# Will this change to a Trainium2 kernel pass its check?

The kernel runs 3 model parts in a row (siglip, confl, internlm) on the 8 cores of one Trainium2 chip. It is written with Tile and Bass and kept as a source tree under src/, which a build step joins into one file. The check builds it, runs it in the instruction-level simulator with the race detector on, and compares the outputs with a reference. The source before the change passes.

## The change

~~~diff
--- a/src/common/consts.py
+++ b/src/common/consts.py
@@ -17,6 +17,7 @@
     v.wait_ge(s.con_pool, 1)
     v.drain()
     v.tensor_copy(a["ident32"][:, :], ident[:, :])
+    v.tensor_reduce(a["parity"][:, :], ident[:, :].rearrange("p (n z) -> p z n", z=2), AX.X, ALU.add)
     v.tensor_reduce(fold[:, :], ident[:, :].rearrange("p (g t) -> p t g", g=4), AX.X, ALU.add)
     v.tensor_copy(selg[:, :].rearrange("p (g t) -> p g t", g=4), ident[0:4, 0:4].unsqueeze(2).broadcast_to([4, 4, 32]))
     src = ident[:, :].rearrange("p (g u i) -> p g u i", g=4, u=2)[:, :, 1, :].unsqueeze(1).broadcast_to([128, 2, 4, 16])
--- a/src/common/own.py
+++ b/src/common/own.py
@@ -5,7 +5,7 @@
 ALU = mybir.AluOpType
 BANK = 5
 BIAS = (0, 1, 4, 5, 6, 7)
-DIRECT = ((3, 4), (2, 3, 4, 5))
+DIRECT = ((0, 3, 4), (0, 2, 3, 4, 5))
 HALVED = (2, 5)
 def place(a, h, k, W):
     return a.f32(BANK + h, W) if k in DIRECT[h] else a["xown"][:, h, 0:W]
--- a/src/common/plan.py
+++ b/src/common/plan.py
@@ -13,7 +13,7 @@
     return out
 def constants():
     yield chain(0, 2176, ("ident", BF, 128, 128), ("sel", BF, 128, 2, 32), ("gsum", F, 128, 128), ("selg", BF, 4, 128),
-                ("perm", BF, 128, 128), ("fold", F, 128, 32), ("ident32", F, 128, 128), ("junk", F, 128, 8), ("ones", F, 128, 1))
+                ("perm", BF, 128, 128), ("fold", F, 128, 32), ("ident32", F, 128, 128), ("junk", F, 128, 8), ("ones", F, 128, 1), ("parity", F, 128, 2))
     yield chain(208352, 208896, ("ones1", F, 1, 128), ("eps", F, 1, 2, 2))
     yield chain(2176, 11072, ("biasA", BF, 128, 9), ("gainA", F, 128, 9), ("vecS", F, 128, 64),
                 ("vecC", F, 128, 64), ("taps", F, 128, 17), ("brow", BF, 4, 8, 288), ("qkvb", F, 128, 6))
@@ -40,14 +40,14 @@
     yield chain(68288, 70336, ("inverse", BF, 128, 3, 128))
     yield chain(67776, 86272, ("it1", F, 128, 256), ("it2", F, 128, 128), ("rot", F, 128, 128), ("prod", F, 128, 256), ("vT", BF, 128, 128),
                 ("vN", BF, 128, 128), ("qI", BF, 128, 128, 2), ("sT", F, 128, 256), ("im", F, 128, 6), ("isum", F, 128, 10),
-                ("iP", F, 128, 2, 128), ("iPb", BF, 128, 2, 128), ("idiag", BF, 128, 2, 128), ("iPT", BF, 128, 128, 2), ("mixI", BF, 128, 2, 128), ("y2o", BF, 128, 256),
+                ("iP", F, 128, 2, 128), ("iPz", BF, 128, 2, 2, 2, 64), ("idiag", BF, 128, 2, 128), ("iPT", BF, 128, 2, 64, 2, 2), ("irm", F, 128, 2, 2), ("mixI", BF, 128, 2, 128), ("y2o", BF, 128, 256),
                 ("rms1", F, 128, 1), ("rms", F, 128, 1), ("rscale", F, 128, 1))
 def weights():
     yield chain(86272, 94464, ("normS", BF, 128, 2, 288), ("normL", BF, 128, 10, 256))
     yield chain(94880, 128480, ("sw_qkv", BF, 128, 3, 9, 144), ("sw_o", BF, 128, 2, 1152), ("sw_up", BF, 128, 9, 538), ("sw_down", BF, 128, 5, 1152))
-    yield chain(94464, 102656, ("v0", BF, 128, 32, 128))
-    yield chain(102656, 110848, ("v1", BF, 128, 32, 128))
-    yield chain(112096, 128480, ("v2", BF, 128, 32, 128), ("v3", BF, 128, 32, 128))
+    yield chain(94464, 102656, ("v0", BF, 128, 16, 2, 128))
+    yield chain(102656, 110848, ("v1", BF, 128, 16, 2, 128))
+    yield chain(112096, 128480, ("v2", BF, 128, 16, 2, 128), ("v3", BF, 128, 16, 2, 128))
     yield chain(128480, 175584, ("cw_f1up", BF, 128, 8, 512), ("cw_f1down", BF, 128, 4, 1024), ("cw_qkv", BF, 128, 3, 8, 128), ("cw_o", BF, 128, 1, 1024),
                 ("cw_pw1", BF, 128, 2, 8, 128), ("cw_pw2", BF, 128, 1, 1024), ("cw_f2up", BF, 128, 8, 512), ("cw_f2down", BF, 128, 4, 1024))
     yield chain(128480, 144864, ("iw_q", BF, 128, 16, 256), ("iw_k", BF, 128, 16, 128), ("iw_v", BF, 128, 16, 128))
--- a/src/common/sems.py
+++ b/src/common/sems.py
@@ -3,7 +3,7 @@
 vec_in1 vec_in2 vec_in3 qk_pe qk_dve qk_act v_pe
 v_act v_dve res_pe h1_act h1_dve vec_in cst_dve vec_pe vec_dve rot_pe rot_dve
 rot_act tab_pe tab_dve norm_in row_in glu_pe glu_act glu_dve cv_pe cv_dve cv_tr
-cv_act sent sent0 il_rms norm_in2 y2_pe y2_act kt_pe kt_act il_pe il_dve il_act il_sq fold_dve il_fold
+cv_act sent sent0 il_rms il_rm il_pt norm_in2 y2_pe y2_act kt_pe kt_act il_pe il_dve il_act il_sq fold_dve il_fold
 fold_pe fold_w fold_k hand_pe y_dve""".split()
 HALVES = ["own_pe", "own_dve", "own_act", "res_in"]
 REMOTE = ["gat0", "gat1", "sct00", "sct01", "sct10", "sct11", "conv", "yout0", "yout1", "yout2", "last", "free", "hello", "rms"]
--- a/src/confl/chain.py
+++ b/src/confl/chain.py
@@ -6,7 +6,7 @@
     own.total(nc, a, s, h, k, W)
     own.update(nc, a, s, h, k, W, factor)
 def handover(nc, a, s, h, k, Ws):
-    v, t, x, y, ps = nc.vector, nc.tensor, a["xown"][:, h, :], a[f"y0_{h}"], a.f32(own.BANK + h, Ws)
+    v, t, x, y, ps, new = nc.vector, nc.tensor, a["xown"][:, h, :], a[f"y0_{h}"], a.f32(own.BANK + h, Ws), a.f32(7, W)
     own.seed(nc, a, s, h, k, Ws)
     own.total(nc, a, s, h, k, Ws)
     v.drain()
@@ -14,10 +14,10 @@
     v.tensor_tensor(y[:, :], ps, x[:, 0:Ws], own.ALU.add).then_inc(s.y_dve, 1)
     t.wait_ge(s.y_dve, h + 1)
     for g, lo, n, src, first in MOVES:
-        t.matmul(ps[32 * g : 32 * g + 32, lo : lo + n], a["ident"][:, 32 * src : 32 * src + 32], y[:, first : first + n], start=True, stop=True, skip_group_check=True)
-    own.epsilon(nc, a, h, k, False).then_inc(s.hand_pe, 1)
+        i = t.matmul(new[32 * g : 32 * g + 32, lo : lo + n], a["ident"][:, 32 * src : 32 * src + 32], y[:, first : first + n], start=True, stop=True, skip_group_check=True)
+    i.then_inc(s.hand_pe, 1)
     v.wait_ge(s.hand_pe, h + 1)
-    v.tensor_copy(x[:, 0:W], ps[:, 0:W])
+    v.tensor_copy(x[:, 0:W], new)
     v.drain()
     own.rows(nc, a, s, h, x[:, 0:W])
 def norm(a, n):
--- a/src/internlm/mix.py
+++ b/src/internlm/mix.py
@@ -20,16 +20,20 @@
 def values(nc, a, s, stream):
     t, n = nc.tensor, B // 2
     t.wait_ge(s.il_dve, 6)
-    t.wait_ge(s.il_act, 3)
+    t.wait_ge(s.il_act, 6)
+    weights = a["iPT"][:, :, :, :, :].rearrange("p g n x z -> p n x z g")
     for half, bank in enumerate(BANKS):
         ps, mine = a.f32(bank, 2 * n), slice(half * n, half * n + n)
         out = ps.rearrange("p (g b) -> p b g", g=2)
         t.matmul(ps.rearrange("p (g b) -> p g b", g=2), a["vN"][:, :], a["idiag"][:, :, mine], start=True, stop=False, skip_group_check=True)
-        for b in range(B)[mine]:
+        for b in range(half * n, half * n + n, 2):
             part, c = divmod(b, plan.VB)
-            if b % plan.KB == 0 and b // plan.KB in plan.VAL:
-                t.wait_ge(*stream.at(plan.VAL[b // plan.KB]))
-            x = t.matmul(out[:, b - half * n, :], a[f"v{part}"][:, c, :], a["iPT"][:, b, :], start=False, stop=b % n == n - 1, skip_group_check=True)
+            if b % plan.KB == 0:
+                for which in (0, 100):
+                    t.wait_ge(*stream.at(plan.VAL[b // plan.KB] + which))
+            for i in range(2):
+                last = b % n == n - 2 and i == 1
+                x = t.matmul(out[:, b % n : b % n + 2, :], a[f"v{part}"][:, c // 2, i, :], weights[:, b // 2, i, :, :], start=False, stop=last, skip_group_check=True)
         x.then_inc(s.il_pe, 1)
         nc.vector.wait_ge(s.il_pe, 10 + half)
         nc.vector.tensor_copy(a["mixI"][:, :, mine], ps.rearrange("p (g b) -> p g b", g=2)).then_inc(s.il_dve, 1)
--- a/src/internlm/plan.py
+++ b/src/internlm/plan.py
@@ -1,5 +1,5 @@
 KEY = range(40, 48)
-VAL = {first: 50 + first for first in range(7)}
+VAL = range(50, 58)
 W = range(60, 66)
 WO = 66
 KB, KQ, VB = 16, 8, 32
@@ -12,11 +12,13 @@
     src = ins["internlm_k_past"].rearrange("(c b) k (q r) e -> c (b k q) (r e)", b=KB, q=KQ)
     for c in chunks:
         stream.load(eng, KEY[c], a["kTc"][:, KB * c : KB * c + KB, :].rearrange("p b e -> p (b e)"), src[c, :, :])
-def values(eng, a, stream, ins, first, end):
-    src = ins["internlm_v_past"].rearrange("b k s e -> s (b k) e")
-    c, lo = divmod(KB * first, VB)
-    n = KB * (end - first)
-    stream.load(eng, VAL[first], a[f"v{c}"][:, lo : lo + n, :], src[:, KB * first : KB * end, :])
+def values(eng, a, stream, ins, chunks):
+    for c in chunks:
+        src = ins["internlm_v_past"][KB * c : KB * c + KB].rearrange("(n z) k (p x) e -> z p (n k) (x e)", z=2, x=2)
+        part, lo = divmod(KB * c, VB)
+        for z in range(2):
+            out = a[f"v{part}"][64 * z : 64 * z + 64, lo // 2 : lo // 2 + KB // 2, :, :].rearrange("p n x e -> p n (x e)")
+            stream.load(eng, VAL[c] + 100 * (1 - z), out, src[z])
 def weights(eng, a, stream, ins):
     for i, n in enumerate("qkv"):
         for t in range(2):
--- a/src/internlm/scores.py
+++ b/src/internlm/scores.py
@@ -58,18 +58,27 @@
     d.drain()
     d.reciprocal(t[:, 6:8], t[:, 4:6])
     d.drain()
-    for g in range(2):
-        x = d.tensor_scalar(a["iPb"][:, g, :], a["iP"][:, g, :], t[:, 6 + g : 7 + g], None, ALU.mult)
+    rm = a["irm"]
+    d.tensor_tensor(rm[:, :, :], t[:, 6:8].unsqueeze(1).broadcast_to([128, 2, 2]), a["parity"][:, :].unsqueeze(2).broadcast_to([128, 2, 2]), ALU.mult).then_inc(s.il_rm, 1)
+    d.drain()
+    sc.wait_ge(s.il_rm, 1)
+    for z in range(2):
+        p = a["iP"][:, :, :].rearrange("b g (p x) -> b g x p", x=2)
+        x = d.tensor_scalar(a["iPz"][:, 0, :, z, :], p[:, 0], rm[:, z, 0:1], None, ALU.mult)
+        y = sc.activation(a["iPz"][:, 1, :, z, :], p[:, 1], ACT.Copy, scale=rm[:, z, 1:2])
     x.then_inc(s.il_dve, 1)
+    y.then_inc(s.il_act, 1)
     d.tensor_scalar(t[:, 8:10], t[:, 2:4], r, None, ALU.mult)
     d.drain()
     for g in range(2):
         d.tensor_scalar(a["idiag"][:, g, :], a["ident"][:, :], t[:, 8 + g : 9 + g], t[:, 6 + g : 7 + g], ALU.mult, ALU.mult)
-    nc.tensor.wait_ge(s.il_dve, 5)
-    pt = a.b16(4, 256)
-    for g in range(2):
-        x = nc.tensor.transpose(pt[:, g * 128 : g * 128 + 128], a["iPb"][:, g, :], a["ident"][:, :])
-    x.then_inc(s.il_pe, 1)
-    d.wait_ge(s.il_pe, 9)
-    d.tensor_copy(a["iPT"][:, :, :], pt.rearrange("p (g b) -> p b g", g=2)).then_inc(s.il_dve, 1)
+    for g, (ready, bank, eng, done) in enumerate(((s.il_dve, 4, d, s.il_dve), (s.il_act, 6, sc, s.il_act))):
+        nc.tensor.wait_ge(ready, 5)
+        pt = a.b16(bank, 256)
+        for x in range(2):
+            i = nc.tensor.transpose(pt[:, x * 128 : x * 128 + 128], a["iPz"][:, g, x, :, :].rearrange("b z p -> b (z p)"), a["ident"][:, :])
+        i.then_inc(s.il_pt, 1)
+        eng.wait_ge(s.il_pt, g + 1)
+        src, out = pt.rearrange("p (x n z) -> p n x z", x=2, z=2), a["iPT"][:, g, :, :, :]
+        (eng.copy if g else eng.tensor_copy)(out, src).then_inc(done, 1)
 
--- a/src/prologue.py
+++ b/src/prologue.py
@@ -38,7 +38,7 @@
 def bulk(nc, a, s, stream, ins, rows, pid):
     wait = lambda sem, n: nc.sync.wait_ge(sem, ARRIVE * n)
     keys = lambda *r: iplan.keys(nc.sync, a, stream, ins, range(*r))
-    values = lambda *r: iplan.values(nc.sync, a, stream, ins, *r)
+    values = lambda *r: iplan.values(nc.sync, a, stream, ins, range(*r))
     wait(s.gat[1], 1)
     splan.load_rest(nc, a, s, stream, ins)
     cplan.load_first(nc, a, stream, ins)
@@ -59,7 +59,7 @@
     wait(s.gat[1], 4)
     cplan.load_gated(nc, a, s, ins, pid)
     iplan.weights(nc.sync, a, stream, ins)
-    values(0, 1)
+    values(2)
     wait(s.sct[1][1], 4)
     keys(6, 7)
     wait(s.gat[1], 5)
@@ -68,15 +68,14 @@
     wait(s.conv, 1)
     cplan.load_last(nc.sync, a, stream, ins, cplan.F2DOWN)
     wait(s.sct[1][1], 5)
+    values(2, 3)
+    wait(s.gat[0], 6)
+    values(3, 4)
+    wait(s.sct[1][1], 6)
+    values(4, 5)
+    wait(s.gat[1], 7)
     iplan.last(nc.sync, a, stream, ins)
-    wait(s.gat[0], 6)
-    values(1, 2)
-    wait(s.sct[1][1], 6)
-    for c in (2, 3, 4):
-        values(c, c + 1)
-    wait(s.gat[1], 7)
-    values(5, 6)
-    values(6, 8)
+    values(5, 8)
 def columns(nc, a, s, vs, vt, vc):
     ps = a.f32(7, vs.w)
     nc.tensor.wait_ge(s.col_act, 1)
--- a/src/schedule.py
+++ b/src/schedule.py
@@ -31,10 +31,12 @@
     warm(nc, a, 5, 4)
     schain.settle(nc, a, s, 0)
     own.launch(nc, a, s, 0, 0, 288)
+    own.save(nc, a, s, 0, 0, 288)
     schain.collect(nc, a, s, 1)
     warm(nc, a, 4, 4)
     schain.settle(nc, a, s, 1)
     own.launch(nc, a, s, 1, 0, 288)
+    own.save(nc, a, s, 1, 0, 288)
     warm(nc, a, 7, 4)
     up_bias = a["vecS"][:, vs.col["b_up"] : vs.col["b_up"] + 4], S("b_up_t")
     sff.up(nc, a, s, stream, 0, up_bias, {})
@@ -54,6 +56,7 @@
     nc.tensor.wait_ge(s.tab_dve, 3)
     key(0)
     nc.tensor.wait_ge(s.up_act, 14)
+    warm(nc, a, 9, 0)
     up1(1, {2: lambda: got(0, 2, 0.5), 3: lambda: go(0, 2, 1)})
     down1(1, {})
     nc.gpsimd.wait_ge(s.sct[1][1], ARRIVE * 3)
@@ -63,6 +66,7 @@
     got(1, 2, 0.5, True)
     go(1, 2, 1)
     nc.tensor.wait_ge(s.kt_act, 4)
+    warm(nc, a, 10, 0)
     cqkv.project(nc, a, s, stream, 0, 4, C1)
     out(1, 2)
     cqkv.rotate(nc, a, s, 0)
@@ -108,6 +112,7 @@
         for c in (5, 6) if h else ():
             key(c)
         keep(h, 4)
+    warm(nc, a, 7, 2)
     up2 = lambda j, h, hooks: ff.up(nc, a, s, stream, h, "f2", 18 + 4 * j, 6, C("b_f2up"), cplan.F2UP, hooks)
     down2 = lambda j, h, hooks, later=None: ff.down(nc, a, s, stream, h, "f2", 18 + 4 * j, (48 + 4 * j, 36 + 4 * j, 12), cplan.F2DOWN, hooks, later)
     for t in range(2):
~~~

## Review

The diff rewrites the tail of src/internlm/scores.py: it adds the semaphores il_rm and il_pt, makes the scalar engine write half of iPz, and uses PSUM banks 4 and 6. Which increments of il_dve, il_act and il_pe stand before the changed tail, and which accesses use banks 4 and 6?

~~~text
$ cat -n src/internlm/scores.py | sed -n '1,76p'
1	from concourse import mybir
2	from src.common import mlp
3	from src.common.exchange import ARRIVE
4	from src.internlm.config import B, SCALE
5	ALU = mybir.AluOpType
6	ACT = mybir.ActivationFunctionType
7	AX = mybir.AxisListType
8	LATE = 96
9	def cached(nc, a, s, hook):
10	    t, ps = nc.tensor, a.f32(2, 256)
11	    out = ps.rearrange("p (g b) -> p b g", g=2)
12	    for bank in (2, 3):
13	        mlp.free(nc, s, bank)
14	    t.wait_ge(s.il_dve, 2)
15	    for b in range(B):
16	        if b == LATE:
17	            t.wait_ge(s.il_dve, 3)
18	            for g in range(2):
19	                x = t.matmul(fresh(a)[:, g : g + 1], a["prod"][:, g * B : g * B + B], a["ones"][:, 0:1], start=True, stop=True, skip_group_check=True)
20	            x.then_inc(s.il_pe, 1)
21	        x = t.matmul(out[:, b, :], a["kTc"][:, b, :], a["qI"][:, b, :], start=b == 0, stop=b == B - 1, skip_group_check=True)
22	    x.then_inc(s.il_pe, 1)
23	    nc.scalar.wait_ge(s.il_pe, 6)
24	    nc.scalar.copy(a["sT"][:, :], ps).then_inc(s.il_act, 1)
25	    t.wait_ge(s.il_act, 1)
26	    t.transpose(a.b16(6, B), a["vT"][:, :], a["ident"][:, :]).then_inc(s.il_pe, 1)
27	    nc.scalar.wait_ge(s.il_pe, 7)
28	    nc.scalar.copy(a["vN"][:, :], a.b16(6, B)).then_inc(s.il_act, 1)
29	    t.wait_ge(s.il_act, 2)
30	    for g in range(2):
31	        x = t.transpose(a.f32(3, 256)[:, g * 128 : g * 128 + 128], a["sT"][:, g * 128 : g * 128 + 128], a["ident32"][:, :])
32	    x.then_inc(s.il_pe, 1)
33	    hook()
34	def fresh(a):
35	    return a.bank[1][:, 256:258]
36	def softmax(nc, a, s, gap):
37	    v, sc = a.f32(3, 256).rearrange("p (g s) -> p g s", g=2), nc.scalar
38	    d, m, t, r, scale = nc.vector, a["im"], a["isum"], a["rms"][:, 0:1], a["rscale"][:, 0:1]
39	    sn = m[:, 4:6]
40	    d.wait_ge(s.rms, ARRIVE)
41	    d.tensor_scalar(scale, r, SCALE, None, ALU.mult)
42	    d.wait_ge(s.il_pe, 5)
43	    d.tensor_scalar(sn, fresh(a), r, None, ALU.mult)
44	    d.wait_ge(s.il_pe, 8)
45	    d.tensor_reduce(m[:, 0:2], v, AX.X, ALU.max)
46	    d.drain()
47	    d.tensor_tensor(m[:, 0:2], m[:, 0:2], sn, ALU.max)
48	    d.drain()
49	    d.tensor_scalar(m[:, 2:4], m[:, 0:2], scale, -1.0, ALU.mult, ALU.mult).then_inc(s.il_dve, 1)
50	    sc.wait_ge(s.il_dve, 4)
51	    for g in range(2):
52	        sc.activation(a["iP"][:, g, :], v[:, g, :], ACT.Exp, bias=m[:, 2 + g : 3 + g], scale=scale, accum_out=t[:, g : g + 1])
53	        x = sc.activation(t[:, 2 + g : 3 + g], sn[:, g : g + 1], ACT.Exp, bias=m[:, 2 + g : 3 + g], scale=scale)
54	    x.then_inc(s.il_act, 1)
55	    gap()
56	    d.wait_ge(s.il_act, 4)
57	    d.tensor_tensor(t[:, 4:6], t[:, 0:2], t[:, 2:4], ALU.add)
58	    d.drain()
59	    d.reciprocal(t[:, 6:8], t[:, 4:6])
60	    d.drain()
61	    for g in range(2):
62	        x = d.tensor_scalar(a["iPb"][:, g, :], a["iP"][:, g, :], t[:, 6 + g : 7 + g], None, ALU.mult)
63	    x.then_inc(s.il_dve, 1)
64	    d.tensor_scalar(t[:, 8:10], t[:, 2:4], r, None, ALU.mult)
65	    d.drain()
66	    for g in range(2):
67	        d.tensor_scalar(a["idiag"][:, g, :], a["ident"][:, :], t[:, 8 + g : 9 + g], t[:, 6 + g : 7 + g], ALU.mult, ALU.mult)
68	    nc.tensor.wait_ge(s.il_dve, 5)
69	    pt = a.b16(4, 256)
70	    for g in range(2):
71	        x = nc.tensor.transpose(pt[:, g * 128 : g * 128 + 128], a["iPb"][:, g, :], a["ident"][:, :])
72	    x.then_inc(s.il_pe, 1)
73	    d.wait_ge(s.il_pe, 9)
74	    d.tensor_copy(a["iPT"][:, :, :], pt.rearrange("p (g b) -> p b g", g=2)).then_inc(s.il_dve, 1)
~~~

The printed tail shows il_pe reaching 6, 7 and 8 in cached if the waits match, and the ninth increment on line 72, which the change moves to il_pt. The mix.py hunk keeps its vector wait at 10 + half. Line 54 looks like the third il_act increment, yet line 56 waits for 4. Where over src/ do all increments and waits of il_pe, il_act and il_dve stand?

~~~text
$ grep -rnE 'il_(pe|act|dve|sq|rms|fold)\b' src
src/internlm/mix.py:22:    t.wait_ge(s.il_dve, 6)
src/internlm/mix.py:23:    t.wait_ge(s.il_act, 3)
src/internlm/mix.py:33:        x.then_inc(s.il_pe, 1)
src/internlm/mix.py:34:        nc.vector.wait_ge(s.il_pe, 10 + half)
src/internlm/mix.py:35:        nc.vector.tensor_copy(a["mixI"][:, :, mine], ps.rearrange("p (g b) -> p g b", g=2)).then_inc(s.il_dve, 1)
src/internlm/mix.py:37:    nc.gpsimd.wait_ge(s.il_dve, 8)
src/internlm/mix.py:49:    x.then_inc(s.il_pe, 1)
src/internlm/mix.py:50:    nc.vector.wait_ge(s.il_pe, 12)
src/internlm/mix.py:51:    nc.vector.tensor_copy(a["y2o"][:, :], ps).then_inc(s.il_dve, 1)
src/internlm/mix.py:52:    nc.gpsimd.wait_ge(s.il_dve, 9)
src/internlm/spread.py:10:    v.transpose(a["hsend1"][:, 0:256].rearrange("p (c t) -> p c t", c=8), y.rearrange("p (q c) -> p c q", c=8)).then_inc(s.il_dve, 1)
src/internlm/spread.py:11:    v.tensor_tensor_reduce(tmp, y, y, 1.0, 0.0, ALU.mult, ALU.add, a["mv"][:, 1, 0:1]).then_inc(s.il_sq, 1)
src/internlm/spread.py:13:    nc.gpsimd.wait_ge(s.il_dve, 1)
src/internlm/spread.py:15:    nc.gpsimd.wait_ge(s.il_rms, 1)
src/internlm/spread.py:18:    nc.tensor.wait_ge(s.il_sq, 1)
src/internlm/spread.py:19:    nc.tensor.matmul(a.f32(BANK, 1), a["gsum"][:, :], a["mv"][:, 1, 0:1], start=True, stop=True).then_inc(s.il_pe, 1)
src/internlm/spread.py:22:    v.wait_ge(s.il_pe, 1)
src/internlm/spread.py:26:    v.tensor_copy(a["rms1"][:, :], r).then_inc(s.il_rms, 1)
src/internlm/scores.py:14:    t.wait_ge(s.il_dve, 2)
src/internlm/scores.py:17:            t.wait_ge(s.il_dve, 3)
src/internlm/scores.py:20:            x.then_inc(s.il_pe, 1)
src/internlm/scores.py:22:    x.then_inc(s.il_pe, 1)
src/internlm/scores.py:23:    nc.scalar.wait_ge(s.il_pe, 6)
src/internlm/scores.py:24:    nc.scalar.copy(a["sT"][:, :], ps).then_inc(s.il_act, 1)
src/internlm/scores.py:25:    t.wait_ge(s.il_act, 1)
src/internlm/scores.py:26:    t.transpose(a.b16(6, B), a["vT"][:, :], a["ident"][:, :]).then_inc(s.il_pe, 1)
src/internlm/scores.py:27:    nc.scalar.wait_ge(s.il_pe, 7)
src/internlm/scores.py:28:    nc.scalar.copy(a["vN"][:, :], a.b16(6, B)).then_inc(s.il_act, 1)
src/internlm/scores.py:29:    t.wait_ge(s.il_act, 2)
src/internlm/scores.py:32:    x.then_inc(s.il_pe, 1)
src/internlm/scores.py:42:    d.wait_ge(s.il_pe, 5)
src/internlm/scores.py:44:    d.wait_ge(s.il_pe, 8)
src/internlm/scores.py:49:    d.tensor_scalar(m[:, 2:4], m[:, 0:2], scale, -1.0, ALU.mult, ALU.mult).then_inc(s.il_dve, 1)
src/internlm/scores.py:50:    sc.wait_ge(s.il_dve, 4)
src/internlm/scores.py:54:    x.then_inc(s.il_act, 1)
src/internlm/scores.py:56:    d.wait_ge(s.il_act, 4)
src/internlm/scores.py:63:    x.then_inc(s.il_dve, 1)
src/internlm/scores.py:68:    nc.tensor.wait_ge(s.il_dve, 5)
src/internlm/scores.py:72:    x.then_inc(s.il_pe, 1)
src/internlm/scores.py:73:    d.wait_ge(s.il_pe, 9)
(51 lines in all)
~~~

That list stopped at 40 of 51 lines and did not show the missing il_act increment, because files below src/internlm were cut off. spread.py:19 gives the first il_pe increment, and scores.py gives four before line 72. Which lines of src/internlm/qkv.py hold il_pe, il_act or il_dve, and does it bump il_act?

~~~text
$ grep -rnE 'il_(act|dve|pe)\b.*|def |a\["(iPT|iPb|iP|ones)"\]' src/internlm/qkv.py
9:def fold(nc, a, s, stream, gains, t):
22:def project(nc, a, s, arrived):
32:        m and x.then_inc(s.il_pe, 1)
33:    nc.scalar.wait_ge(s.il_pe, 4)
34:    nc.scalar.copy(a["vT"][:, :], a.f32(7, B)).then_inc(s.il_act, 1)
35:def angles(nc, a):
37:def turn(nc, a, ps, tmp, out):
43:def rotate(nc, a, s):
47:    v.wait_ge(s.il_pe, 2)
48:    turn(nc, a, by_group(a.f32(0, 2 * B)), by_group(a["it1"][:, :]), q).then_inc(s.il_dve, 1)
49:    v.wait_ge(s.il_pe, 3)
53:    v.tensor_tensor(by_group(a["prod"][:, :]), q, k, ALU.mult).then_inc(s.il_dve, 1)
~~~

qkv.py holds conditional il_pe increments on line 32, a wait for 4 on line 33, the missing il_act increment on line 34, and two il_dve increments on lines 48 and 53. Line 72's il_pe increment moves to il_pt, so the exact number decides whether the mix.py wait for 10 + half can end. How often does line 32 increment?

~~~text
$ cat -n src/internlm/qkv.py | sed -n '9,54p'
9	def fold(nc, a, s, stream, gains, t):
10	    v = nc.vector
11	    for i in range(3):
12	        v.wait_ge(*stream.at(plan.W[2 * i + t]))
13	    t and v.drain()
14	    for part in (a["iw_q"], a["iw_k"], a["iw_v"]):
15	        for c in range(K):
16	            w, g = part[:, c, :], gains[:, c : c + 1]
17	            if t:
18	                x = v.scalar_tensor_tensor(w, part[:, K + c, :], g, w, ALU.mult, ALU.add)
19	            else:
20	                x = v.tensor_scalar(w, w, g, None, ALU.mult)
21	    x.then_inc(s.il_fold, 1)
22	def project(nc, a, s, arrived):
23	    t = nc.tensor
24	    t.wait_ge(s.il_fold, 2)
25	    t.wait_ge(s.kt_act, 16)
26	    t.wait_ge(s.gat[1], ARRIVE * arrived)
27	    for m, (bank, lo) in enumerate(OUT):
28	        part, first = ((a["iw_q"], 0), (a["iw_q"], B), (a["iw_k"], 0), (a["iw_v"], 0))[m]
29	        for c in range(K):
30	            w = part[:, c, first : first + B]
31	            x = t.matmul(a.bank[bank][:, lo : lo + B], w, tokens.tile(a["hall1"], c, 1), start=c == 0, stop=c == K - 1)
32	        m and x.then_inc(s.il_pe, 1)
33	    nc.scalar.wait_ge(s.il_pe, 4)
34	    nc.scalar.copy(a["vT"][:, :], a.f32(7, B)).then_inc(s.il_act, 1)
35	def angles(nc, a):
36	    nc.vector.tensor_scalar(a["taps"][HALF[1], 16:17], a["taps"][HALF[1], 16:17], -1.0, None, ALU.mult)
37	def turn(nc, a, ps, tmp, out):
38	    v, cos, sin = nc.vector, a["taps"][:, 15:16], a["taps"][:, 16:17]
39	    for z in range(2):
40	        v.tensor_scalar(tmp[HALF[z], :], ps[HALF[1 - z], :], sin[HALF[1 - z], :], None, ALU.mult)
41	    v.drain()
42	    return v.scalar_tensor_tensor(out, ps, cos, tmp, ALU.mult, ALU.add)
43	def rotate(nc, a, s):
44	    v = nc.vector
45	    q = a["qI"][:, :, :].rearrange("p b g -> p g b")
46	    by_group = lambda t: t.rearrange("p (g b) -> p g b", g=2)
47	    v.wait_ge(s.il_pe, 2)
48	    turn(nc, a, by_group(a.f32(0, 2 * B)), by_group(a["it1"][:, :]), q).then_inc(s.il_dve, 1)
49	    v.wait_ge(s.il_pe, 3)
50	    turn(nc, a, a.f32(1, B), a["it2"][:, 0:B], a["rot"][:, :])
51	    v.drain()
52	    k = a["rot"][:, :].unsqueeze(1).broadcast_to([128, 2, B])
53	    v.tensor_tensor(by_group(a["prod"][:, :]), q, k, ALU.mult).then_inc(s.il_dve, 1)
~~~

Line 32 skips m = 0, so project adds three to il_pe if OUT holds four entries, as the four-tuple on line 28 suggests; with spread.py:19 that is four, and scores.py lines 20, 22, 26 and 32 make eight. After the change line 72's ninth is gone. In mix.py, named by the diff, what adds to il_pe after that, and what must PE wait for before line 49?

~~~text
$ cat -n src/internlm/mix.py | sed -n '1,60p'
1	from src.common import exchange, mlp, outputs
2	from src.common.exchange import ARRIVE
3	from src.common.warm import warm
4	from src.internlm import plan
5	from src.internlm.config import B
6	BANKS = (7, 4)
7	OUT = 0
8	def residual(nc, a, s):
9	    mlp.free(nc, s, 2)
10	    nc.tensor.wait_ge(s.y_dve, 3)
11	    nc.tensor.matmul(a.f32(2, 256), a["perm"][:, :], a["y1_1"][:, :], start=True, stop=True).then_inc(s.y2_pe, 1)
12	    nc.scalar.wait_ge(s.y2_pe, 1)
13	    nc.scalar.copy(a["y2"][:, :], a.f32(2, 256)).then_inc(s.y2_act, 1)
14	    s.pieces[2] = (s.y2_act, 1)
15	def columns(a):
16	    return a["recv1"][:, 0:1, 0:256]
17	def scatter(nc, a, s):
18	    nc.gpsimd.wait_ge(s.y2_act, 1)
19	    exchange.scatter(nc, s, columns(a), a["y2"][:, :].unsqueeze(1), s.free)
20	def values(nc, a, s, stream):
21	    t, n = nc.tensor, B // 2
22	    t.wait_ge(s.il_dve, 6)
23	    t.wait_ge(s.il_act, 3)
24	    for half, bank in enumerate(BANKS):
25	        ps, mine = a.f32(bank, 2 * n), slice(half * n, half * n + n)
26	        out = ps.rearrange("p (g b) -> p b g", g=2)
27	        t.matmul(ps.rearrange("p (g b) -> p g b", g=2), a["vN"][:, :], a["idiag"][:, :, mine], start=True, stop=False, skip_group_check=True)
28	        for b in range(B)[mine]:
29	            part, c = divmod(b, plan.VB)
30	            if b % plan.KB == 0 and b // plan.KB in plan.VAL:
31	                t.wait_ge(*stream.at(plan.VAL[b // plan.KB]))
32	            x = t.matmul(out[:, b - half * n, :], a[f"v{part}"][:, c, :], a["iPT"][:, b, :], start=False, stop=b % n == n - 1, skip_group_check=True)
33	        x.then_inc(s.il_pe, 1)
34	        nc.vector.wait_ge(s.il_pe, 10 + half)
35	        nc.vector.tensor_copy(a["mixI"][:, :, mine], ps.rearrange("p (g b) -> p g b", g=2)).then_inc(s.il_dve, 1)
36	def gather(nc, a, s):
37	    nc.gpsimd.wait_ge(s.il_dve, 8)
38	    exchange.gather(nc, s, a["hall0"][:, :, 0:256], a["mixI"][:, :, :].rearrange("p g b -> p (g b)"), s.gat[0])
39	def project(nc, a, s, stream, arrived):
40	    t, ps = nc.tensor, a.f32(OUT, 256)
41	    t.wait_ge(*stream.at(plan.WO))
42	    t.wait_ge(s.free, ARRIVE)
43	    t.matmul(ps, a["ident"][:, :], columns(a)[:, 0, :], start=True, stop=False, skip_group_check=True)
44	    warm(nc, a, 10, 1)
45	    t.wait_ge(s.gat[0], ARRIVE * arrived)
46	    for k in range(16):
47	        r, g = divmod(k, 2)
48	        x = t.matmul(ps, a["hall0"][:, r, g * 128 : g * 128 + 128], a["iw_o"][:, k, :], start=False, stop=k == 15, skip_group_check=True)
49	    x.then_inc(s.il_pe, 1)
50	    nc.vector.wait_ge(s.il_pe, 12)
51	    nc.vector.tensor_copy(a["y2o"][:, :], ps).then_inc(s.il_dve, 1)
52	    nc.gpsimd.wait_ge(s.il_dve, 9)
53	    outputs.send_columns(nc, s, a["y2all"], a["y2o"][:, :], s.last)
~~~

mix.py adds to il_pe on line 33 once per half and on line 49, which stands behind gat[0] on line 45; gather on line 37 needs il_dve 8 from the second copy. With eight before, the halves reach 10 while vector wants 11. The other il_pe increment in the earlier list is in spread.py: does it run once per call, or inside a loop that supplies the missing one?

~~~text
$ cat -n src/internlm/spread.py | sed -n '1,30p'
1	from concourse import mybir
2	from src.common import exchange
3	from src.common.rsqrt import rsqrt1
4	from src.internlm.config import EPS
5	ALU = mybir.AluOpType
6	BANK = 6
7	def turn(nc, a, s):
8	    v, y, tmp = nc.vector, a["y1_1"][:, :], a["tmp1"][:, 0:256]
9	    v.drain()
10	    v.transpose(a["hsend1"][:, 0:256].rearrange("p (c t) -> p c t", c=8), y.rearrange("p (q c) -> p c q", c=8)).then_inc(s.il_dve, 1)
11	    v.tensor_tensor_reduce(tmp, y, y, 1.0, 0.0, ALU.mult, ALU.add, a["mv"][:, 1, 0:1]).then_inc(s.il_sq, 1)
12	def launch(nc, a, s):
13	    nc.gpsimd.wait_ge(s.il_dve, 1)
14	    exchange.gather(nc, s, a["hall1"][:, :, 0:256], a["hsend1"][:, 0:256], s.gat[1])
15	    nc.gpsimd.wait_ge(s.il_rms, 1)
16	    nc.gpsimd.remote_dma_broadcast_einops(a["rms"][:, :], a["rms1"][16:32, :], remote_sem=s.rms, local_sem=s.sent, repeat="R i f -> S (R i) f")
17	def average(nc, a, s):
18	    nc.tensor.wait_ge(s.il_sq, 1)
19	    nc.tensor.matmul(a.f32(BANK, 1), a["gsum"][:, :], a["mv"][:, 1, 0:1], start=True, stop=True).then_inc(s.il_pe, 1)
20	def factor(nc, a, s):
21	    v, tot = nc.vector, a["tot"][:, 1, :]
22	    v.wait_ge(s.il_pe, 1)
23	    v.tensor_scalar(tot[:, 1:2], a.f32(BANK, 1), -1.0 / 256, -EPS, ALU.mult, ALU.add)
24	    r = rsqrt1(v, tot[:, 1:2], a["nw"][:, 1, :])
25	    v.drain()
26	    v.tensor_copy(a["rms1"][:, :], r).then_inc(s.il_rms, 1)
~~~

The mix.py lines leave two facts open that decide the total: how many entries OUT in qkv.py has, and how often each function holding an il_pe increment is called, for instance once per half. Which lines over src/ define OUT, import these internlm modules and call spread, project, cached, softmax, values and gather?

~~~text
$ grep -rnE '^OUT\b|^from src\.internlm|^import .*internlm|\b(iqkv|imix|iscores|ispread|scores|mix|spread|qkv|internlm)\.(\w+)\(nc|il_pe.*split|^il_|s\.il_pe *=' src
src/prologue.py:4:from src.internlm import plan as iplan
src/schedule.py:12:from src.internlm import keys, mix, scores, spread
src/schedule.py:13:from src.internlm import qkv as iqkv
src/schedule.py:94:    iqkv.angles(nc, a)
src/schedule.py:114:        iqkv.fold(nc, a, s, stream, C(f"ilm_g{t}"), t)
src/schedule.py:122:        spread.turn(nc, a, s)
src/schedule.py:124:        spread.average(nc, a, s)
src/schedule.py:125:        spread.factor(nc, a, s)
src/schedule.py:129:    spread.launch(nc, a, s)
src/schedule.py:131:    mix.residual(nc, a, s)
src/schedule.py:135:    mix.scatter(nc, a, s)
src/schedule.py:140:    iqkv.project(nc, a, s, 7)
src/schedule.py:141:    iqkv.rotate(nc, a, s)
src/schedule.py:142:    scores.cached(nc, a, s, lambda: (own.seed(nc, a, s, 0, 5, 256), own.total(nc, a, s, 0, 5, 256)))
src/schedule.py:143:    scores.softmax(nc, a, s, lambda: own.add(nc, a, s, 0, 5, 256, 0.5))
src/schedule.py:165:        mix.values(nc, a, s, stream)
src/schedule.py:166:        mix.gather(nc, a, s)
src/schedule.py:174:        mix.project(nc, a, s, stream, 7)
src/internlm/mix.py:4:from src.internlm import plan
src/internlm/mix.py:5:from src.internlm.config import B
src/internlm/mix.py:7:OUT = 0
src/internlm/spread.py:4:from src.internlm.config import EPS
src/internlm/scores.py:4:from src.internlm.config import B, SCALE
src/internlm/qkv.py:4:from src.internlm import plan
src/internlm/qkv.py:5:from src.internlm.config import B, K
src/internlm/qkv.py:7:OUT = ((0, 0), (0, B), (1, 0), (7, 0))
src/internlm/keys.py:2:from src.internlm import plan
src/siglip/start.py:13:    qkv.clear(nc, a, s)
src/siglip/start.py:14:    qkv.scale_k(nc, a, s, stream)
src/siglip/start.py:16:        qkv.fold(nc, a, s, stream, part)
src/siglip/start.py:17:    qkv.scale(nc, a, s, stream, 0)
src/siglip/start.py:19:    qkv.scale(nc, a, s, stream, 2)
src/siglip/start.py:21:    qkv.biases(nc, a, s, cols)
src/siglip/start.py:22:    qkv.keys(nc, a, s, 0, range(4))
src/siglip/start.py:23:    qkv.order(nc, a, s, 0)
src/siglip/start.py:25:    qkv.keep_q(nc, a, s, 0)
src/siglip/start.py:26:    qkv.keys(nc, a, s, 1, (2, 3))
src/siglip/start.py:27:    qkv.keep_k(nc, a, s)
src/siglip/start.py:28:    qkv.order(nc, a, s, 1)
src/siglip/attn.py:12:        qkv.keys(nc, a, s, 1, (0, 1))
(43 lines in all)
~~~

spread.py:17-19 has no loop and gives one increment; qkv.py:7 gives OUT four entries, so line 32 gives three. schedule.py calls project, cached, softmax and mix.values, with spread and values indented. Are those indented calls inside a loop that repeats them?

~~~text
$ cat -n src/schedule.py | sed -n '106,183p'
106	        go(h, 4, 3)
107	        out(h, 4)
108	        for c in (5, 6) if h else ():
109	            key(c)
110	        keep(h, 4)
111	    up2 = lambda j, h, hooks: ff.up(nc, a, s, stream, h, "f2", 18 + 4 * j, 6, C("b_f2up"), cplan.F2UP, hooks)
112	    down2 = lambda j, h, hooks, later=None: ff.down(nc, a, s, stream, h, "f2", 18 + 4 * j, (48 + 4 * j, 36 + 4 * j, 12), cplan.F2DOWN, hooks, later)
113	    for t in range(2):
114	        iqkv.fold(nc, a, s, stream, C(f"ilm_g{t}"), t)
115	    up2(0, 1, {})
116	    down2(0, 1, {})
117	    own.seed(nc, a, s, 1, 5, 256)
118	    up2(1, 0, {2: lambda: got(1, 5, 0.5, True)})
119	    def last_norm():
120	        own.average(nc, a, s, 1, 5)
121	        chain.final(nc, a, s, 1, 5)
122	        spread.turn(nc, a, s)
123	    def last_factor():
124	        spread.average(nc, a, s)
125	        spread.factor(nc, a, s)
126	    rest = []
127	    last_norm()
128	    down2(1, 0, {2: last_factor}, rest)
129	    spread.launch(nc, a, s)
130	    key(7)
131	    mix.residual(nc, a, s)
132	    nc.gpsimd.wait_ge(s.gat[1], ARRIVE * 7)
133	    for send in rest:
134	        send()
135	    mix.scatter(nc, a, s)
136	    warm(nc, a, 20, 0)
137	def tail(nc, a, s, full):
138	    outputs.send(nc, s, s.yout1, (full[2], a["y1_1"][:, :], 0))
139	    table(nc, a, ACT.Exp, 5)
140	    iqkv.project(nc, a, s, 7)
141	    iqkv.rotate(nc, a, s)
142	    scores.cached(nc, a, s, lambda: (own.seed(nc, a, s, 0, 5, 256), own.total(nc, a, s, 0, 5, 256)))
143	    scores.softmax(nc, a, s, lambda: own.add(nc, a, s, 0, 5, 256, 0.5))
144	    outputs.arrived(nc.scalar, s.yout1, 1)
145	    nc.scalar.nop().then_inc(s.fin1, 1)
146	def run(tc, ins, outs):
147	    nc = tc.nc
148	    ins = {n: t[(slice(None),) * len(t.shape)] for n, t in ins.items()}
149	    a = Arena(nc, plan.SLAB)
150	    for table in plan.tables():
151	        a.place(table)
152	    s, stream = Sems(tc), Stream(tc)
153	    vs, vc, vt = vectors.Vectors(), vectors.Vectors(), vectors.Vectors()
154	    rows = (outs[0], outs[1][0:256, :], outs[1][256:512, :])
155	    full = [nc.dram_tensor(f"full{i}", list(o.shape), BF) for i, o in enumerate(rows)]
156	    norms = nc.dram_tensor("norms", [10, 1024], BF)
157	    done = {(s.fin, 1): [full[0][:, :]], (s.fin1, 1): [full[2][:, :]], (s.fin3, 1): [full[1][:, :]], (s.fin2, 1): a.listed(None, range(8)) + [norms[:, :]]}
158	    with tc.tile_critical(name="layers", done=done):
159	        pid = prologue.first(nc, a, s, stream, ins, vs, vc, vt, norms[:, :])
160	        start.run(nc, a, s, stream, a["vecS"][:, vs.col["b_q"] :], lambda: prologue.first_columns(nc, a, s, vs), lambda: prologue.columns(nc, a, s, vs, vt, vc),
161	                  lambda: prologue.small(nc, a, s, stream, ins))
162	        prologue.bulk(nc, a, s, stream, ins, norms[:, :], pid)
163	        blocks(nc, a, s, stream, vs, vc, full)
164	        tail(nc, a, s, full)
165	        mix.values(nc, a, s, stream)
166	        mix.gather(nc, a, s)
167	        own.rows(nc, a, s, 0, own.place(a, 0, 5, 256))
168	        own.average(nc, a, s, 0, 5)
169	        chain.final(nc, a, s, 0, 5)
170	        nc.gpsimd.wait_ge(s.y_dve, 4)
171	        outputs.send(nc, s, s.yout2, (full[1], a["y1_0"][:, :], 0))
172	        outputs.arrived(nc.scalar, s.yout2, 1)
173	        nc.scalar.nop().then_inc(s.fin3, 1)
174	        mix.project(nc, a, s, stream, 7)
175	        outputs.arrived(nc.sync, s.yout0, 2)
176	        nc.sync.nop().then_inc(s.fin, 1)
177	        nc.gpsimd.wait_ge(s.sent, 16 * (1 + 24 + 15 + 2))
178	        nc.gpsimd.wait_ge(s.sent0, outputs.ENGINES.bit_count() * 5)
179	        nc.gpsimd.wait_ge(s.hello, 16)
180	        outputs.arrived(nc.gpsimd, s.last, 1)
181	        nc.gpsimd.nop().then_inc(s.fin2, 1)
182	    for i in (0, 2, 1):
183	        outputs.store(nc.sync, rows[i], full[i], pid < 1)
~~~

schedule.py:137-145 and 165-174 call project, cached, softmax and values once, outside loops; lines 122 and 124 run in last_norm and last_factor. Open besides il_pe: DIRECT gains stage 0 and own.save keeps it. In own.py, named by the diff, which bank and which waits do seed, save, update and launch use?

~~~text
$ cat -n src/common/own.py | sed -n '1,80p'
1	from concourse import mybir
2	from src.common import exchange
3	from src.common.exchange import ARRIVE
4	from src.common.rsqrt import rsqrt1
5	ALU = mybir.AluOpType
6	BANK = 5
7	BIAS = (0, 1, 4, 5, 6, 7)
8	DIRECT = ((3, 4), (2, 3, 4, 5))
9	HALVED = (2, 5)
10	def place(a, h, k, W):
11	    return a.f32(BANK + h, W) if k in DIRECT[h] else a["xown"][:, h, 0:W]
12	def ones(a, h, k):
13	    return (a["selh"], a["selgh"]) if k in DIRECT[h] and k in HALVED else (a["sel"], a["selg"])
14	def stat(a, h):
15	    return a.bank[BANK + h][:, 500:502]
16	def epsilon(nc, a, h, k, first):
17	    return nc.tensor.matmul(stat(a, h), a["ones1"][:, :], a["eps"][:, int(k > 0), :], start=first, stop=False, skip_group_check=True)
18	def seed(nc, a, s, h, k, W):
19	    t, ps, direct = nc.tensor, a.f32(BANK + h, W), k in DIRECT[h]
20	    t.wait_ge(s.own_dve[h], 2 * k + 2)
21	    t.wait_ge(s.own_act[h], sum(j < k for j in DIRECT[h]))
22	    if direct:
23	        t.matmul(ps, a["ident32"][:, :], a["xown"][:, h, 0:W], start=True, stop=False, skip_group_check=True)
24	    epsilon(nc, a, h, k, not direct)
25	    t.matmul(ps, ones(a, h, k)[1][:, :], a["brow"][:, BIAS[k], 0:W], start=False, stop=False, skip_group_check=True)
26	def total(nc, a, s, h, k, W):
27	    t, ps, recv, sel = nc.tensor, a.f32(BANK + h, W), a[f"recv{h}"], ones(a, h, k)[0]
28	    for u in range(2):
29	        t.wait_ge(s.sct[h][u], ARRIVE * (k + 1))
30	        for g in range(4):
31	            i = t.matmul(ps[32 * g : 32 * g + 32, :], sel[:, u, :], recv[:, u, g * W : g * W + W], start=False, stop=u == 1, skip_group_check=True)
32	    i.then_inc(s.own_pe[h], 1)
33	def add(nc, a, s, h, k, W, factor):
34	    v, x = nc.vector, a["xown"][:, h, 0:W]
35	    v.drain()
36	    v.wait_ge(s.own_pe[h], 2 * k + 2)
37	    if k not in DIRECT[h]:
38	        v.scalar_tensor_tensor(x, a.f32(BANK + h, W), factor, x, ALU.mult, ALU.add)
39	        v.drain()
40	def update(nc, a, s, h, k, W, factor=1.0):
41	    add(nc, a, s, h, k, W, factor)
42	    rows(nc, a, s, h, place(a, h, k, W))
43	def rows(nc, a, s, h, x):
44	    v, st, mv = nc.vector, a["st"][:, h, :], a["mv"][:, h, :]
45	    v.bn_stats(st, x)
46	    v.drain()
47	    v.bn_aggr(mv, st)
48	    v.drain()
49	    v.scalar_tensor_tensor(mv[:, 1:2], mv[:, 0:1], mv[:, 0:1], mv[:, 1:2], ALU.mult, ALU.add).then_inc(s.own_dve[h], 1)
50	def average(nc, a, s, h, k):
51	    nc.tensor.wait_ge(s.own_dve[h], 2 * k + 3)
52	    nc.tensor.matmul(stat(a, h), a["gsum"][:, :], a["mv"][:, h, :], start=False, stop=True, skip_group_check=True).then_inc(s.own_pe[h], 1)
53	def moments(nc, a, s, h, k):
54	    v, ps, tot = nc.vector, stat(a, h), a["tot"][:, h, :]
55	    v.wait_ge(s.own_pe[h], 2 * k + 3)
56	    v.tensor_scalar(tot[:, 2:3], ps[:, 0:1], ps[:, 0:1], ps[:, 1:2], ALU.mult, ALU.subtract)
57	    return ps[:, 0:1], rsqrt1(v, tot[:, 2:3], a["nw"][:, h, :])
58	def normalize(nc, a, s, h, k, W, gain, bias):
59	    v, xn, tmp = nc.vector, a[f"xn{h}"][:, 0:W], a[f"tmp{h}"][:, 0:W]
60	    mean, r = moments(nc, a, s, h, k)
61	    v.scalar_tensor_tensor(tmp, place(a, h, k, W), mean, gain, ALU.subtract, ALU.mult)
62	    v.drain()
63	    v.scalar_tensor_tensor(xn, tmp, r, bias, ALU.mult, ALU.add)
64	    turn(nc, a, s, h, W)
65	def turn(nc, a, s, h, W):
66	    v, xn, K = nc.vector, a[f"xn{h}"][:, 0:W], W // 32
67	    v.drain()
68	    v.transpose(a[f"hsend{h}"][:, 0:W].rearrange("p (c t) -> p c t", c=K), xn.rearrange("p (q c) -> p c q", c=K)).then_inc(s.own_dve[h], 1)
69	def save(nc, a, s, h, k, W):
70	    nc.scalar.wait_ge(s.own_dve[h], 2 * k + 4)
71	    nc.scalar.copy(a["xown"][:, h, 0:W], place(a, h, k, W)).then_inc(s.own_act[h], 1)
72	def launch(nc, a, s, h, k, W, hold=True):
73	    nc.gpsimd.wait_ge(s.own_dve[h], 2 * k + 4)
74	    exchange.gather(nc, s, a[f"hall{h}"][:, :, 0:W], a[f"hsend{h}"][:, 0:W], s.gat[h])
75	    if hold:
76	        nc.gpsimd.wait_ge(s.gat[h], ARRIVE * (k + 2))
~~~

Second open hazard from the diff: handover now writes bank 7 and drops own.epsilon, then reads new into x. In src/confl/chain.py, which wait stands ahead of the MOVES matmuls?

~~~text
$ cat -n src/confl/chain.py | sed -n '1,50p'
1	from src.common import own
2	from src.confl.config import W
3	MOVES = ((0, 0, 256, 0, 0), (1, 0, 32, 0, 256), (1, 32, 224, 1, 0), (2, 0, 64, 1, 224), (2, 64, 192, 2, 0), (3, 0, 96, 2, 192), (3, 96, 160, 3, 0))
4	def collect(nc, a, s, h, k, factor, seeded=False):
5	    seeded or own.seed(nc, a, s, h, k, W)
6	    own.total(nc, a, s, h, k, W)
7	    own.update(nc, a, s, h, k, W, factor)
8	def handover(nc, a, s, h, k, Ws):
9	    v, t, x, y, ps = nc.vector, nc.tensor, a["xown"][:, h, :], a[f"y0_{h}"], a.f32(own.BANK + h, Ws)
10	    own.seed(nc, a, s, h, k, Ws)
11	    own.total(nc, a, s, h, k, Ws)
12	    v.drain()
13	    v.wait_ge(s.own_pe[h], 2 * k + 2)
14	    v.tensor_tensor(y[:, :], ps, x[:, 0:Ws], own.ALU.add).then_inc(s.y_dve, 1)
15	    t.wait_ge(s.y_dve, h + 1)
16	    for g, lo, n, src, first in MOVES:
17	        t.matmul(ps[32 * g : 32 * g + 32, lo : lo + n], a["ident"][:, 32 * src : 32 * src + 32], y[:, first : first + n], start=True, stop=True, skip_group_check=True)
18	    own.epsilon(nc, a, h, k, False).then_inc(s.hand_pe, 1)
19	    v.wait_ge(s.hand_pe, h + 1)
20	    v.tensor_copy(x[:, 0:W], ps[:, 0:W])
21	    v.drain()
22	    own.rows(nc, a, s, h, x[:, 0:W])
23	def norm(a, n):
24	    return a["normL"][:, 2 * n, :], a["normL"][:, 2 * n + 1, :]
25	def settle(nc, a, s, h, k, n):
26	    own.average(nc, a, s, h, k)
27	    own.normalize(nc, a, s, h, k, W, *norm(a, n))
28	def final(nc, a, s, h, k):
29	    v, x, tmp, (gain, bias) = nc.vector, own.place(a, h, k, W), a[f"tmp{h}"][:, 0:W], norm(a, 4)
30	    mean, r = own.moments(nc, a, s, h, k)
31	    v.scalar_tensor_tensor(tmp, x, mean, gain, own.ALU.subtract, own.ALU.mult)
32	    v.drain()
33	    v.scalar_tensor_tensor(a[f"y1_{h}"][:, :], tmp, r, bias, own.ALU.mult, own.ALU.add).then_inc(s.y_dve, 1)
~~~

Third open hazard: the value loads are reordered and split in two, with keys shifted by 100, and mix.values waits on both. In src/prologue.py, which the diff changes, which waits stand around the bulk loads on the sync engine?

~~~text
$ cat -n src/prologue.py | sed -n '36,82p'
36	    splan.load_rows(nc, a, stream, ins)
37	    cplan.load_rows(nc, a, stream, ins)
38	def bulk(nc, a, s, stream, ins, rows, pid):
39	    wait = lambda sem, n: nc.sync.wait_ge(sem, ARRIVE * n)
40	    keys = lambda *r: iplan.keys(nc.sync, a, stream, ins, range(*r))
41	    values = lambda *r: iplan.values(nc.sync, a, stream, ins, *r)
42	    wait(s.gat[1], 1)
43	    splan.load_rest(nc, a, s, stream, ins)
44	    cplan.load_first(nc, a, stream, ins)
45	    nc.sync.wait_ge(s.vec_pe, 4)
46	    wait(s.sct[1][1], 1)
47	    keys(0, 1)
48	    wait(s.gat[1], 2)
49	    cplan.norms(nc, a, s, rows)
50	    wait(s.sct[0][1], 2)
51	    keys(1, 3)
52	    cplan.load(nc, a, stream, ins, cplan.WO)
53	    wait(s.sct[1][1], 2)
54	    cplan.load(nc, a, stream, ins, cplan.WQ)
55	    keys(3, 4)
56	    wait(s.sct[0][1], 3)
57	    keys(4, 6)
58	    cplan.load(nc, a, stream, ins, cplan.PW2)
59	    wait(s.gat[1], 4)
60	    cplan.load_gated(nc, a, s, ins, pid)
61	    iplan.weights(nc.sync, a, stream, ins)
62	    values(0, 1)
63	    wait(s.sct[1][1], 4)
64	    keys(6, 7)
65	    wait(s.gat[1], 5)
66	    cplan.load_last(nc.sync, a, stream, ins, cplan.F2UP)
67	    keys(7, 8)
68	    wait(s.conv, 1)
69	    cplan.load_last(nc.sync, a, stream, ins, cplan.F2DOWN)
70	    wait(s.sct[1][1], 5)
71	    iplan.last(nc.sync, a, stream, ins)
72	    wait(s.gat[0], 6)
73	    values(1, 2)
74	    wait(s.sct[1][1], 6)
75	    for c in (2, 3, 4):
76	        values(c, c + 1)
77	    wait(s.gat[1], 7)
78	    values(5, 6)
79	    values(6, 8)
80	def columns(nc, a, s, vs, vt, vc):
81	    ps = a.f32(7, vs.w)
82	    nc.tensor.wait_ge(s.col_act, 1)
~~~

Fourth open hazard: il_rm and il_pt enlarge the list in src/common/sems.py. What does that file do with the names, and does it limit or share semaphores?

~~~text
$ cat -n src/common/sems.py | sed -n '1,50p'
1	LOCAL = """zero up_pe up_act dn_pe dn_act dn_dve at_s at_m at_e at_r at_p at_t
2	at_c at_v at_x con_pool con_dve col_act fin fin1 fin2 fin3 pw_in
3	vec_in1 vec_in2 vec_in3 qk_pe qk_dve qk_act v_pe
4	v_act v_dve res_pe h1_act h1_dve vec_in cst_dve vec_pe vec_dve rot_pe rot_dve
5	rot_act tab_pe tab_dve norm_in row_in glu_pe glu_act glu_dve cv_pe cv_dve cv_tr
6	cv_act sent sent0 il_rms norm_in2 y2_pe y2_act kt_pe kt_act il_pe il_dve il_act il_sq fold_dve il_fold
7	fold_pe fold_w fold_k hand_pe y_dve""".split()
8	HALVES = ["own_pe", "own_dve", "own_act", "res_in"]
9	REMOTE = ["gat0", "gat1", "sct00", "sct01", "sct10", "sct11", "conv", "yout0", "yout1", "yout2", "last", "free", "hello", "rms"]
10	class Sems:
11	    def __init__(self, tc):
12	        for n in LOCAL:
13	            setattr(self, n, tc.alloc_semaphore(n))
14	        for n in HALVES:
15	            setattr(self, n, [tc.alloc_semaphore(f"{n}{h}") for h in range(2)])
16	        for n in REMOTE:
17	            setattr(self, n, tc.alloc_semaphore(n, fresh=True))
18	        self.pieces = {}
19	        self.gat, self.sct = (self.gat0, self.gat1), ((self.sct00, self.sct01), (self.sct10, self.sct11))
~~~

sems.py creates one semaphore for each name in LOCAL and applies no limit of its own, so il_pt and il_pe are separate counts. own.py shows own.save adding the own_act step that seed awaits; other users of bank 7 around handover were not read. prologue.py shows no sync wait on il_pe. Does the changed kernel stop at the il_pe wait for 11?

## Verdict

1. The change moves the transposes' increment (scores.py:72) from il_pe to il_pt, but leaves mix.py:34 at 10 + half and mix.py:50 at 12.
2. Before: spread.py:19 gives 1; qkv.py:32 skips m = 0 of the four entries in qkv.py:7 and gives 3; scores.py:20, 22, 26 and 32 give 4; line 72 gives 1. Sum 9. The halves in mix.py:33 gave 10 and 11, and line 49 gave 12. schedule.py:140-174 calls project, cached, softmax, values and mix.project once each, outside loops.
3. Now: 1 + 3 + 4 = 8, then 9 and 10 from the halves. Vector's wait for 10 passes only after the second half; its wait for 11 needs mix.py:49.
4. On PE, line 49 stands behind gat[0] (line 45). The gather feeding it waits for il_dve 8 (line 37), which is the second copy on line 35, behind the wait for 11. The cycle closes: deadlock.
5. il_dve stays 4, 5, 6, then 7 and 8; il_act is 1 (qkv.py:34), 2, 3, 4, then 5 and 6. The numbers of those waits still match their increments, though il_dve 8 is held up by the cycle in 4. il_rm precedes its wait on another engine.
6. Bank 6: vN's copy (scores.py:28) precedes il_act 5, which PE awaits, so the new transposes there are ordered.
7. Still open, weighed lower: bank 7 in handover, SBUF under the earlier value loads. The sizes of v0 to v3 are unchanged.

Forecast: deadlock.

## The check

~~~text
tile_stack_siglip_confl_internlm.py: 41 modules, 1606 lines
E   concourse.bass_interp.DeadlockException: Deadlock detected!
Core 3 deadlocked waiting for Sem165 (il_dve), sem=7 is_ge 8 in I-4420
Core 3 deadlocked waiting for Sem97 (barrier_Pool_Activation_PE_DVE_SP_release), sem=0 is_ge 1 in I-5680: ACT EventSemaphore wait:S[barrier_Pool_Activation_PE_DVE_SP_release]>=1  update:S[barrier_Pool_Activation_PE_DVE_SP_release]--1 layer=timed_kernel
Core 3 deadlocked waiting for Sem177 (own_dve0), sem=12 is_ge 13 in I-4427
Core 3 deadlocked waiting for Sem164 (il_pe), sem=10 is_ge 11 in I-4418
Core 3 deadlocked waiting for Sem121 (fin2), sem=0 is_ge 1 in I-5442:  SP DMACopy no_sync_deps=[I-5441] wait:S[fin2]>=1 out=[dt.bfloat16@out_2_set:R[SP_tmp_5607][[2048, 128], [1, 2048]], R64[SP_bcreg1_lo:SP_bcreg1_hi]] in=[dt.bfloat16@timed_kernel/y2all_139_set:[[2048, 128], [1, 2048]], R64[SP_bcreg1_lo:SP_bcreg1_hi]] queue=qSPDynamicHW mode=Copy oob_is_err=False cce_op=AluOpType.bypass single_packet=False ant_dge_precooked=True  update:S[DMAHW3_88]+=16 layer=timed_kernel
(cores stuck: [0, 1, 2, 3, 4, 5, 6, 7]; every core's waits and its program are in check.log)
1 failed
~~~

## Finding the cause

Core 3 stopped with il_pe at 10 against a wait for 11 and il_dve at 7 against 8, as the count gave; all eight cores were stuck. The earlier grep was cut at 40 of 51 lines. In the changed tree, which lines over src/ wait on il_pe or il_pt or add to them, so that the renumbering misses no waiter?

~~~text
$ grep -rnE 's\.(il_pe|il_pt)\b' src
src/internlm/mix.py:37:        x.then_inc(s.il_pe, 1)
src/internlm/mix.py:38:        nc.vector.wait_ge(s.il_pe, 10 + half)
src/internlm/mix.py:53:    x.then_inc(s.il_pe, 1)
src/internlm/mix.py:54:    nc.vector.wait_ge(s.il_pe, 12)
src/internlm/spread.py:19:    nc.tensor.matmul(a.f32(BANK, 1), a["gsum"][:, :], a["mv"][:, 1, 0:1], start=True, stop=True).then_inc(s.il_pe, 1)
src/internlm/spread.py:22:    v.wait_ge(s.il_pe, 1)
src/internlm/scores.py:20:            x.then_inc(s.il_pe, 1)
src/internlm/scores.py:22:    x.then_inc(s.il_pe, 1)
src/internlm/scores.py:23:    nc.scalar.wait_ge(s.il_pe, 6)
src/internlm/scores.py:26:    t.transpose(a.b16(6, B), a["vT"][:, :], a["ident"][:, :]).then_inc(s.il_pe, 1)
src/internlm/scores.py:27:    nc.scalar.wait_ge(s.il_pe, 7)
src/internlm/scores.py:32:    x.then_inc(s.il_pe, 1)
src/internlm/scores.py:42:    d.wait_ge(s.il_pe, 5)
src/internlm/scores.py:44:    d.wait_ge(s.il_pe, 8)
src/internlm/scores.py:80:        i.then_inc(s.il_pt, 1)
src/internlm/scores.py:81:        eng.wait_ge(s.il_pt, g + 1)
src/internlm/qkv.py:32:        m and x.then_inc(s.il_pe, 1)
src/internlm/qkv.py:33:    nc.scalar.wait_ge(s.il_pe, 4)
src/internlm/qkv.py:47:    v.wait_ge(s.il_pe, 2)
src/internlm/qkv.py:49:    v.wait_ge(s.il_pe, 3)
~~~

The uncut list of il_pe lines over src/ shows three waits numbered above the moved increment: mix.py:38 for both halves and mix.py:54; scores.py and qkv.py wait for at most 8, which eight increments still supply. The patch lowers those waits by one and keeps il_pt. Does the kernel then run through and match the reference?

The message names vector's wait for il_pe 11 with the count at 10 and a wait for il_dve 8 with the count at 7. The change moved the increment after the softmax transposes from il_pe to il_pt (scores.py:80), so il_pe stands at 8 before mix.values: 1 from spread.py:19, 3 from qkv.py:32, 4 from scores.py:20, 22, 26 and 32. The two halves (mix.py:37) raise it to 9 and 10, but mix.py:38 still waits for 10 and 11. The eleventh would come from mix.py:53, which on PE follows the wait for gat[0]; that gather waits for il_dve 8, the second copy held behind the wait for 11. All eight cores stop.

~~~diff
--- a/src/internlm/mix.py
+++ b/src/internlm/mix.py
@@ -35,7 +35,7 @@
                 last = b % n == n - 2 and i == 1
                 x = t.matmul(out[:, b % n : b % n + 2, :], a[f"v{part}"][:, c // 2, i, :], weights[:, b // 2, i, :, :], start=False, stop=last, skip_group_check=True)
         x.then_inc(s.il_pe, 1)
-        nc.vector.wait_ge(s.il_pe, 10 + half)
+        nc.vector.wait_ge(s.il_pe, 9 + half)
         nc.vector.tensor_copy(a["mixI"][:, :, mine], ps.rearrange("p (g b) -> p g b", g=2)).then_inc(s.il_dve, 1)
 def gather(nc, a, s):
     nc.gpsimd.wait_ge(s.il_dve, 8)
@@ -51,7 +51,7 @@
         r, g = divmod(k, 2)
         x = t.matmul(ps, a["hall0"][:, r, g * 128 : g * 128 + 128], a["iw_o"][:, k, :], start=False, stop=k == 15, skip_group_check=True)
     x.then_inc(s.il_pe, 1)
-    nc.vector.wait_ge(s.il_pe, 12)
+    nc.vector.wait_ge(s.il_pe, 11)
     nc.vector.tensor_copy(a["y2o"][:, :], ps).then_inc(s.il_dve, 1)
     nc.gpsimd.wait_ge(s.il_dve, 9)
     outputs.send_columns(nc, s, a["y2all"], a["y2o"][:, :], s.last)
~~~

The check likely passes: vector copies each half at il_pe 9 and 10, il_dve reaches 8, the gather starts, and the final copy runs at 11. What stays open is whether bank 7 in handover or the earlier value loads hide a second fault that the deadlock concealed.

~~~text
tile_stack_siglip_confl_internlm.py: 41 modules, 1606 lines
Relative error of output 0 in the simulator: 3.650e-03
Relative error of output 1 in the simulator: 4.978e-03
Relative error of output 2 in the simulator: 6.309e-03
1 passed
~~~

The fix was run again with one part left out at a time (lines of the changed kernel):
- src/internlm/mix.py:38: needed; without it: E   concourse.bass_interp.DeadlockException: Deadlock detected!
- src/internlm/mix.py:54: needed; without it: E   concourse.bass_interp.DeadlockException: Deadlock detected!

## Why

The change moved the increment after the softmax transposes in src/internlm/scores.py from il_pe to il_pt, but left the waits in src/internlm/mix.py at 10 + half and 12. Eight increments precede mix.values, so its two halves raise il_pe only to 9 and 10. Vector then waits for 11, which mix.project would supply on PE behind gat[0]; the gather feeding it waits for il_dve 8, from the copy behind that same vector wait. Core 3 stopped with il_pe at 10 of 11 and il_dve at 7 of 8. With 9 + half and 11 the check passed; with either edit left out it deadlocked.

In these runs the il_pe waits in mix.py held when each asked for the count reached by the step it awaited; with an earlier increment moved away, an old number ended in deadlock.

Read before the verdict: src/internlm/scores.py:1-76, src/internlm/qkv.py:9-54, src/internlm/mix.py:1-60, src/internlm/spread.py:1-30, src/schedule.py:106-183, src/common/own.py:1-80, src/confl/chain.py:1-50, src/prologue.py:36-82, src/common/sems.py:1-50.
